# Will this change to a Trainium2 kernel pass its check?

The kernel runs 3 model parts in a row (fnetl, yuan, dsdec) on the 8 cores of one Trainium2 chip. It is written with Tile and Bass and kept as a source tree under src/, which a build step joins into one file. The check builds it, runs it in the instruction-level simulator with the race detector on, and compares the outputs with a reference. The source before the change passes.

## The change

~~~diff
--- a/src/dsdec/loads.py
+++ b/src/dsdec/loads.py
@@ -15,11 +15,9 @@
     return Load(place, kit.arena[place], kit.arena[place][:], kit.ins[name][:, :, :].rearrange("(k p) h e -> p k (h e)", k=KC))
 def first(kit):
     a, ins, out = kit.arena, kit.ins, []
-    for b in (2, 0, 1):
-        out += sequence(kit, b)
-    out += angles(kit) + [latent(kit, "WUK", "dsdec_w_uk"), latent(kit, "WUV", "dsdec_w_uv")]
-    out += layout.load(kit, "WQ3", "dsdec_w_q") + layout.load(kit, "WKV", "dsdec_w_kv")
-    return out + [Load("GCR", a["GCR"], a["GCR"][:, :], ins["dsdec_g_c"][:].unsqueeze(0).to_broadcast([3, 512]))]
+    out += sequence(kit, 2) + sequence(kit, 0) + angles(kit) + [latent(kit, "WUK", "dsdec_w_uk")]
+    out += layout.load(kit, "WQ3", "dsdec_w_q") + layout.load(kit, "WKV", "dsdec_w_kv") + sequence(kit, 1)
+    return out + [latent(kit, "WUV", "dsdec_w_uv"), Load("GCR", a["GCR"], a["GCR"][:, :], ins["dsdec_g_c"][:].unsqueeze(0).to_broadcast([3, 512]))]
 def rest(kit):
     a, ins = kit.arena, kit.ins
     out = layout.paired(layout.load(kit, "WG3", "dsdec_w_gate", 4), layout.load(kit, "WU3", "dsdec_w_up", 4))
--- a/src/fnetl/loads.py
+++ b/src/fnetl/loads.py
@@ -13,6 +13,6 @@
         for place, name in (("CD", "fnetl_cos_d"), ("SD", "fnetl_sin_d")):
             rows = ins[name][:, :].rearrange("(k p) f -> p k f", k=KP)
             out.append(Load(f"{place}{k}", a[place], a[place][:, k : k + 2, :], rows[:, k : k + 2, :]))
-    out += [constants.load_of(kit, "TABF", constants.tables())] + layout.load(kit, "WU1", "fnetl_w_m0up", 2)
+    out += layout.load(kit, "WU1", "fnetl_w_m0up", 2) + [constants.load_of(kit, "TABF", constants.tables())]
     return out + layout.load(kit, "WD1", "fnetl_w_m0down", 2)
 
--- a/src/fnetl/stage_ffn.py
+++ b/src/fnetl/stage_ffn.py
@@ -7,8 +7,7 @@
 GELU, ALU = mybir.ActivationFunctionType.Gelu_apprx_tanh, mybir.AluOpType
 ALL = 8 * HALF
 BIAS_BANK = 7
-EVEN_BANKS, AHEAD = (5, 6, 7, 0, 1, 2, 3, 4), 4
-FIRST_FOLDS = 4
+EVEN_BANKS, AHEAD = (5, 6, 7, 0, 1, 2, 3, 4), 6
 def residual(kit):
     nc, a, dve, pool = kit.nc, kit.arena, kit.dve, kit.pool
     both = a["STAT"][:, 0:KD]
@@ -83,25 +82,26 @@
 def even_up(kit):
     nc, a, pe, act, dve = kit.nc, kit.arena, kit.pe, kit.act, kit.dve
     with kit.section("fnetl_even_up") as s:
-        folds = FoldHalves(kit, ("WK", range(KD)), ("WQ", range(FIRST_FOLDS)))
-        up(kit, EVEN, (4, 5, 6, 7), lambda m: folds.steps(3))
-        kit.stream.feed(until="WV", after=(pe, 3))
+        folds = FoldHalves(kit, ("WK", range(KD)))
+        up(kit, EVEN, (4, 5, 6, 7), lambda m: folds.steps(2))
+        kit.stream.feed(until="WQ", after=(pe, 3))
         nc.scalar.preload_act_table_set(norm.TABLES)
         s.ends_all(pe, act)
         s.last()
         s.ends(pe, *a.get("IN1", "WU1"))
-        s.ends(act, *a.get("H1", "STAT", "WK", "WQ", "FOLD", "YGA"))
-        s.ends(dve, *a.get("YGA", "WK", "WQ", "FOLD"))
-def even_down_ahead(kit):
-    for m in range(0, AHEAD, 2):
+        s.ends(act, *a.get("H1", "STAT", "WK", "FOLD", "YGA"))
+        s.ends(dve, *a.get("YGA", "WK", "FOLD"))
+def even_down_ahead(kit, first, last):
+    for m in range(first, last, 2):
         pair = (m, m + 1)
-        down_products(kit, EVEN, pair, [kit.arena.bank(EVEN_BANKS[n], ALL) for n in pair])
+        kit.pe.tick(down_products(kit, EVEN, pair, [kit.arena.bank(EVEN_BANKS[n], ALL) for n in pair])[-1])
 def even_down(kit):
     a, pe, act, dve = kit.arena, kit.pe, kit.act, kit.dve
     with kit.section("fnetl_even_down") as s:
-        folds = FoldHalves(kit, ("WQ", range(FIRST_FOLDS, KD)))
-        down(kit, s, EVEN, EVEN_BANKS, made=AHEAD, meanwhile=lambda m: folds.steps(1))
-        kit.stream.feed(until="UP1:0", after=(pe, 2))
+        folds = FoldHalves(kit, ("WQ", range(KD)))
+        folds.steps(2)
+        down(kit, s, EVEN, EVEN_BANKS, made=AHEAD, meanwhile=lambda m: folds.steps(2))
+        kit.stream.feed(until="UP0:1", after=(pe, 1))
         s.ends_all(pe, act, dve)
         s.last()
         s.ends(pe, *a.get("H1", "WD1"))
--- a/src/fnetl/stage_norm.py
+++ b/src/fnetl/stage_norm.py
@@ -14,10 +14,10 @@
     with kit.section("fnetl_norm") as s:
         full = summed(kit, s, ODD, "SUM0", (0, 1))
         banks, sums = [[a.bank(bank, 4 * HALF)] for bank in (0, 1)], [a.bank(bank, HALF) for bank in (2, 3)]
-        count, rate = norm.centered(kit, full, banks, sums, vec(kit, "fnetl_g_b0"), tokens=HALF, meanwhile=lambda: stage_ffn.even_down_ahead(kit))
+        count, rate = norm.centered(kit, full, banks, sums, vec(kit, "fnetl_g_b0"), tokens=HALF, meanwhile=lambda: stage_ffn.even_down_ahead(kit, 0, 4))
         act.hold(nc.vector, count)
         dve.chain()
-        enter.run(kit, s, a["CV"][:, :, :HALF], rate, a.bank(4, HALF))
+        enter.run(kit, s, a["CV"][:, :, :HALF], rate, a.bank(4, HALF), lambda: stage_ffn.even_down_ahead(kit, 4, stage_ffn.AHEAD))
         s.last()
         s.ends(pe, *a.get("CB", "IDF", "X1R", "VB", "SQ", "SQ2", "ONES_B", "H1", "WD1"))
         s.ends(act, *a.get("VB", "VS", "CV", "SQ", "LNR", "Y0T", "EPS", "SQ2"))
--- a/src/fnetl/stage_rows.py
+++ b/src/fnetl/stage_rows.py
@@ -8,7 +8,7 @@
 def partial(kit):
     nc, a = kit.nc, kit.arena
     with kit.section("fnetl_dft") as s:
-        kit.stream.feed(until="TABF")
+        kit.stream.feed(until="WU1:0")
         rank = nc.scalar.partition_id()
         rows = kit.ins["fnetl_x"][bass.ds(rank // 2 * (2 * ROWS), 2 * ROWS), :].rearrange("(w p) f -> p w f", w=2)
         kit.stream.aside(nc.scalar, [constants.own_masks(kit, rank * 128), Load("XH", a["XH"], a["XH"][:], rows)], 0)
@@ -24,7 +24,7 @@
 def run(kit):
     nc, a, pe, act, dve, pool = kit.nc, kit.arena, kit.pe, kit.act, kit.dve, kit.pool
     with kit.section("fnetl_rows") as s:
-        kit.stream.feed(until="WU1:1", after=(pool, pool.tick(nc.gpsimd.nop())))
+        kit.stream.feed(until="TABF", after=(pool, pool.tick(nc.gpsimd.nop())))
         banks, full = dft.whole_sums(kit, s, lambda: constants.turn_vectors(kit, 5))
         count, rate = norm.centered(kit, full, banks, [a.bank(4, 80), a.bank(7, 80)], vec(kit, "fnetl_g_a0"), tokens=ROWS)
         act.hold(nc.vector, count)
--- a/src/yuan/enter.py
+++ b/src/yuan/enter.py
@@ -9,7 +9,7 @@
     dve.tick(nc.vector.tensor_tensor(cv, cv, norm.over(rate, KZ), MULT))
     dve.chain()
     return [dve.tick(nc.vector.tensor_tensor(out, cv, norm.along(vec(kit, "fnetl_b_b0"), ROWS), ADD)) for out in outs]
-def run(kit, s, cv, rate, total):
+def run(kit, s, cv, rate, total, meanwhile):
     nc, a, pe, act, dve = kit.nc, kit.arena, kit.pe, kit.act, kit.dve
     squares, z = a["SQ2"][:, 0:KZ, :], part_of(a["Y0T"][:], ODD)
     sent, made = scaled(kit, cv, rate, a["ZR"][:], z)
@@ -17,6 +17,7 @@
     dve.hold(nc.scalar, made)
     act.hold(nc.tensor, act.tick(nc.scalar.activation(squares, z, ACTF.Square)))
     pe.hold(nc.scalar, pe.tick(norm.column_sum(kit, total, squares)))
+    meanwhile()
     norm.inverse_rms(kit, total, ROWS, 1024, place=a["LNZ"])
     s.ends(act, a["LNZ"])
 
--- a/src/yuan/loads.py
+++ b/src/yuan/loads.py
@@ -8,7 +8,7 @@
         for c, name in enumerate(("yuan_cos", "yuan_sin"))
     ]
 def plan(kit):
-    out = layout.load(kit, "WK", "yuan_w_k") + layout.load(kit, "WQ", "yuan_w_q") + angles(kit)
+    out = layout.load(kit, "WK", "yuan_w_k") + angles(kit) + layout.load(kit, "WQ", "yuan_w_q")
     return out + layout.load(kit, "WV", "yuan_w_v") + gate_up(kit, 0)[:2] + layout.load(kit, "WO", "yuan_w_o")
 def gate_up(kit, half):
     gate, up = (layout.load(kit, f"{place}{half}", name, 2, 8 * half) for place, name in (("GATE", "yuan_w_gate"), ("UP", "yuan_w_up")))
~~~

## Review

Nothing has been printed yet apart from the change itself, which reorders weight loads in three plans and moves fold and product work in the fnetl stages. Which files make up the source tree, and where do the loads and the stream lie?

~~~text
$ wc -l src/*
     1 src/NAME
   206 src/build.py
    33 src/common/arena.py
    67 src/common/constants.py
    27 src/common/evacuate.py
    81 src/common/exchange.py
    15 src/common/fold.py
    19 src/common/kit.py
    14 src/common/layout.py
    13 src/common/lines.py
    53 src/common/norm.py
   170 src/common/plan.py
    33 src/common/section.py
    58 src/common/stream.py
    24 src/dsdec/config.py
    30 src/dsdec/loads.py
    42 src/dsdec/new_token.py
   117 src/dsdec/stage_attend.py
    46 src/dsdec/stage_cache.py
    82 src/dsdec/stage_ffn.py
    31 src/dsdec/stage_finish.py
    37 src/dsdec/stage_out.py
   109 src/dsdec/stage_queries.py
    23 src/fnetl/config.py
    84 src/fnetl/dft.py
    17 src/fnetl/loads.py
   109 src/fnetl/stage_ffn.py
    54 src/fnetl/stage_norm.py
    40 src/fnetl/stage_rows.py
     5 src/main.py
    94 src/schedule.py
   138 src/yuan/attend.py
    20 src/yuan/config.py
    21 src/yuan/enter.py
    19 src/yuan/loads.py
    36 src/yuan/prepare.py
    77 src/yuan/project.py
    23 src/yuan/stage_attention.py
    89 src/yuan/stage_ffn.py
    24 src/yuan/stage_finish.py
    37 src/yuan/stage_norm.py
  2218 total
~~~

The listing shows the tree, with src/common/stream.py at 58 lines. How does the stream feed loads, on which queues, and what does the until name with the after pair do to a load's waits?

~~~text
$ cat -n src/common/stream.py | sed -n '1,58p'
1	from collections import namedtuple
2	RING = 7
3	Load = namedtuple("Load", "key target dst src")
4	Ticket = namedtuple("Ticket", "section sem value")
5	def kilobytes(load):
6	    return load.dst.free_nbytes() / 1024
7	class Stream:
8	    def __init__(self, tc):
9	        self.nc = tc.nc
10	        self.sems = [tc.alloc_semaphore(f"stream_{i}") for i in range(RING)]
11	        self.counts = [0] * RING
12	        self.turn = 0
13	        self.section = None
14	        self.group = []
15	        self.pending, self.tickets = [], {}
16	        self.sides = [tc.alloc_semaphore(f"stream_side{i}") for i in range(2)]
17	    def enter(self, section):
18	        self.section, self.counts = section, [0] * RING
19	    def plan(self, *lists):
20	        for loads in lists:
21	            self.pending += loads
22	    def feed(self, size=None, *, until=None, after=None):
23	        if after:
24	            after[0].hold(self.nc.sync, after[1])
25	        if until:
26	            size = sum(map(kilobytes, self.pending[: 1 + max(i for i, x in enumerate(self.pending) if x.key == until)]))
27	        while self.pending and size >= kilobytes(self.pending[0]) - 0.01:
28	            load = self.pending.pop(0)
29	            size -= kilobytes(load)
30	            self.start(load)
31	    def aside(self, engine, loads, lane):
32	        for load in loads:
33	            engine.dma_start(load.dst, load.src).then_inc(self.sides[lane], 16)
34	        for load in loads:
35	            self.section.at(self.sides[lane], 16 * len(loads), (load.target,))
36	            self.tickets[load.key] = [Ticket(self.section, self.sides[lane], 16 * len(loads))]
37	    def start(self, load):
38	        engine = self.nc.sync
39	        if self.group and self.group[-1].key != load.key:
40	            self.close()
41	        i = self.turn % RING
42	        if not self.group and self.counts[i]:
43	            engine.wait_ge(self.sems[i], self.counts[i])
44	        engine.dma_start(load.dst, load.src).then_inc(self.sems[i], 16)
45	        self.counts[i] += 16
46	        self.group.append(load)
47	    def close(self):
48	        if self.group:
49	            i = self.turn % RING
50	            self.section.at(self.sems[i], self.counts[i], {id(load.target): load.target for load in self.group}.values())
51	            self.tickets.setdefault(self.group[0].key, []).append(Ticket(self.section, self.sems[i], self.counts[i]))
52	            self.group = []
53	            self.turn += 1
54	    def hold(self, engine, *keys):
55	        self.close()
56	        for ticket in (t for key in keys for t in self.tickets[key]):
57	            if ticket.section is self.section:
58	                engine.wait_ge(ticket.sem, ticket.value)
~~~

Lines 1 to 58 of src/common/stream.py show seven rotating semaphores fed on nc.sync in plan order, with a feed budget in kilobytes. A ticket is waited on only inside its own section, so the section ends carry the rest. How does src/schedule.py order the sections and the stream's plan?

~~~text
$ cat -n src/schedule.py | sed -n '1,80p'
1	from src.common.exchange import gather, scatter, scatter_rows, scatter_tokens, to_partner, to_root
2	from src.common.kit import Kit
3	from src.dsdec import config as dsdec_config
4	from src.dsdec import loads as dsdec_loads
5	from src.dsdec import stage_attend, stage_cache, stage_out, stage_queries
6	from src.dsdec import stage_ffn as dsdec_ffn
7	from src.dsdec import stage_finish as dsdec_finish
8	from src.fnetl import config as fnetl_config
9	from src.fnetl import loads as fnetl_loads
10	from src.fnetl import stage_ffn, stage_norm, stage_rows
11	from src.yuan import config as yuan_config
12	from src.yuan import loads as yuan_loads
13	from src.yuan import prepare, stage_attention, stage_finish
14	from src.yuan import stage_ffn as yuan_ffn
15	from src.yuan import stage_norm as yuan_norm
16	def spec():
17	    return {**fnetl_config.SPEC, **yuan_config.SPEC, **dsdec_config.SPEC}
18	def flat(t):
19	    return t[:].rearrange("p m t -> p (m t)")
20	def run(tc, ins, outs):
21	    kit = Kit(tc, ins, outs)
22	    kit.stream.plan(
23	        fnetl_loads.plan(kit), yuan_loads.plan(kit), yuan_loads.gate_up(kit, 0)[2:], yuan_loads.gate_up(kit, 1),
24	        yuan_loads.down(kit), dsdec_loads.first(kit), dsdec_loads.rest(kit),
25	    )
26	    fnetl(kit)
27	    yuan(kit)
28	    dsdec(kit)
29	    assert not kit.stream.pending, kit.stream.pending[0].key
30	def halves(kit, name):
31	    return (gather(flat(kit.arena[f"{name}{part}"]), kit.arena[f"IN{part}"][:]) for part in range(2))
32	def scatter_parts(kit):
33	    return (scatter(kit.arena[f"OUT{part}"][:], kit.arena[f"SUM{part}"][:]) for part in range(2))
34	def store(kit, engine, out, rows):
35	    for _ in kit.exchange.on_root([engine.engine]):
36	        engine.dma_start(out, rows)
37	def fnetl(kit):
38	    a, exchange = kit.arena, kit.exchange
39	    stage_rows.partial(kit)
40	    exchange.send(to_partner(lambda rank: a["PS"][:, 1 - rank % 2], a["PX"][:]))
41	    stage_rows.run(kit)
42	    exchange.send(*halves(kit, "X1B"))
43	    stage_ffn.odd(kit)
44	    with exchange.over(*a.get("SUM0", "GZ", "RATEZ", "SUME")):
45	        exchange.send(scatter(a["OUT0"][:], a["SUM0"][:]))
46	        stage_ffn.even_up(kit)
47	        prepare.turn_angles(kit, (2, 3))
48	        stage_norm.run(kit)
49	        exchange.send(gather(flat(a["ZR"]), a["GZ"][:]), gather(a["LNZ"][:, 40:80], a["RATEZ"][:]))
50	        stage_ffn.even_down(kit)
51	        exchange.send(scatter(a["OUT1"][:], a["SUME"][:]))
52	def yuan(kit):
53	    a, exchange, send = kit.arena, kit.exchange, kit.exchange.send
54	    with exchange.over(*a.get("SUM0", "SUM1", "IN0", "IN1", "RATE")):
55	        stage_attention.run(kit)
56	        send(*scatter_parts(kit))
57	        stage_norm.even(kit)
58	        yuan_norm.run(kit)
59	        exchange.start(*halves(kit, "H2T"), gather(a["LNR"][:, 80:120], a["RATE"][:]))
60	        stage_norm.even_scaled(kit)
61	        stage_norm.rows(kit, 3)
62	        exchange.arrive(1, block=True)
63	        yuan_ffn.first(kit)
64	        exchange.arrive()
65	    send(to_root(a["Y0R"][:80, :], a["Y0G"][:], lambda r: a["Y0G"][:, r, :]))
66	    store(kit, kit.nc.gpsimd, kit.outs[0][:, :].rearrange("(r p) f -> p r f", r=8), a["Y0G"][:])
67	    yuan_ffn.run(kit)
68	    last_rows = [gather(flat(a[f"P24{part}"]), a[f"GX{part}"][:]) for part in range(2)]
69	    rows = [scatter(a[f"OUT{part}"][:], a[f"IN{part}"][:]) for part in range(2)]
70	    send(*(x for pair in zip(last_rows, rows) for x in pair))
71	def dsdec(kit):
72	    nc, a, send = kit.nc, kit.arena, kit.exchange.send
73	    stage_cache.run(kit)
74	    stage_queries.first(kit)
75	    stage_queries.run(kit)
76	    send(scatter_tokens(a["QS"][:], a["GQ"][:]))
77	    stage_attend.run(kit)
78	    kit.tc.no_sync_barrier()
79	    send(*(scatter_rows(a["CTX"][32 * b : 32 * b + 16, :], a["GC"][8 * b : 8 * b + 8]) for b in range(3)))
80	    stage_out.run(kit)
~~~

The change rewrites even_up, even_down_ahead and even_down in src/fnetl/stage_ffn.py. Which lines set AHEAD, FIRST_FOLDS and the banks, and call the fold steps, in the source before the change?

~~~text
$ cat -n src/fnetl/stage_ffn.py | sed -n '1,80p'
1	from concourse import mybir
2	from src.common import constants, evacuate, norm
3	from src.common.constants import vec
4	from src.common.layout import cols
5	from src.fnetl.config import EVEN, HALF, KD, KF, ODD, ROWS, part_of
6	from src.yuan.prepare import FoldHalves
7	GELU, ALU = mybir.ActivationFunctionType.Gelu_apprx_tanh, mybir.AluOpType
8	ALL = 8 * HALF
9	BIAS_BANK = 7
10	EVEN_BANKS, AHEAD = (5, 6, 7, 0, 1, 2, 3, 4), 4
11	FIRST_FOLDS = 4
12	def residual(kit):
13	    nc, a, dve, pool = kit.nc, kit.arena, kit.dve, kit.pool
14	    both = a["STAT"][:, 0:KD]
15	    dve.hold(nc.gpsimd, dve.tick(nc.vector.tensor_tensor(both, vec(kit, "fnetl_b_a0"), vec(kit, "fnetl_b_m0down"), ALU.add)))
16	    for part in (ODD, EVEN):
17	        x, rate = a["X1R"][:, part], part_of(a["LNR"][:, 80 : 80 + ROWS], part)
18	        pool.tick(nc.gpsimd.tensor_tensor(x, part_of(a["CV"][:], part), norm.over(rate, KD), ALU.mult))
19	        pool.chain()
20	        pool.tick(nc.gpsimd.tensor_tensor(x, x, norm.along(both, HALF), ALU.add))
21	def bias_of(kit):
22	    return kit.arena["STAT"][:, KD : KD + KF]
23	def hidden_bias(kit):
24	    nc, a, pe, dve = kit.nc, kit.arena, kit.pe, kit.dve
25	    column, sums = vec(kit, "fnetl_b_a0"), a.bank(BIAS_BANK, KF)
26	    for m in range(KF):
27	        for k in range(KD):
28	            ins = nc.tensor.matmul(sums[:, m : m + 1], a["WU1"][:, k, cols(m)], column[:, k : k + 1], start=k == 0, stop=k == KD - 1)
29	    pe.hold(nc.vector, pe.tick(ins))
30	    return dve.tick(nc.vector.tensor_tensor(bias_of(kit), sums, vec(kit, "fnetl_b_m0up"), ALU.add))
31	def up(kit, part, banks, meanwhile=None):
32	    nc, a, pe, act = kit.nc, kit.arena, kit.pe, kit.act
33	    got, out = a[f"IN{part}"][:].rearrange("p r (k t) -> p r k t", k=KD), a["H1"][:, :, ALL * part : ALL * part + ALL]
34	    filled = []
35	    for m in range(KF):
36	        for k in range(KD):
37	            ins = nc.tensor.matmul(a.bank(banks[m], ALL), a["WU1"][:, k, cols(m)], got[:, :, k, :], start=k == 0, stop=k == KD - 1)
38	            if m == k == 0:
39	                pe.tick(ins)
40	        full = pe.tick(ins)
41	        if meanwhile:
42	            meanwhile(m)
43	        pe.hold(nc.scalar, full)
44	        filled.append(act.tick(nc.scalar.activation(out[:, m, :], a.bank(banks[m], ALL), GELU, bias=bias_of(kit)[:, m : m + 1])))
45	    return filled
46	def down_products(kit, part, blocks, outs, filled=None):
47	    nc, a = kit.nc, kit.arena
48	    hidden = a["H1"][:, :, ALL * part : ALL * part + ALL]
49	    for i, ks in enumerate((range(KF // 2), range(KF // 2, KF))):
50	        done = []
51	        if filled and blocks[0] == 0:
52	            kit.stream.hold(nc.tensor, f"WD1:{i}")
53	        for m, out in zip(blocks, outs):
54	            for k in ks:
55	                if filled and m == 0:
56	                    kit.act.hold(nc.tensor, filled[k])
57	                ins = nc.tensor.matmul(out, a["WD1"][:, k, cols(m)], hidden[:, k, :], start=k == 0, stop=k == KF - 1)
58	            done.append(ins)
59	    return done
60	def down(kit, s, part, banks, filled=None, made=0, meanwhile=None):
61	    def product(blocks, outs):
62	        return down_products(kit, part, blocks, outs, filled)
63	    evacuate.by_receiver(kit, s, KD, banks, product, per_part=KD, tokens=HALF, part=part, made=made, after_pair=meanwhile)
64	def odd(kit):
65	    nc, a, pe, act, dve, pool = kit.nc, kit.arena, kit.pe, kit.act, kit.dve, kit.pool
66	    with kit.section("fnetl_ffn") as s:
67	        residual(kit)
68	        s.ends(pool, a["X1R"])
69	        bias_done = hidden_bias(kit)
70	        constants.cast_tables_rest(kit)
71	        s.ends(dve, *a.get("TABF", "CB"))
72	        nc.scalar.preload_act_table(GELU)
73	        kit.stream.feed(until="CSN", after=(pe, 2))
74	        dve.hold(nc.tensor, bias_done)
75	        filled = up(kit, ODD, (0, 1, 2, 3))
76	        down(kit, s, ODD, (4, 5, 6, 7, 0, 1, 2, 3), filled)
77	        s.ends_all(pe, act, dve)
78	        s.last()
79	        s.ends(pool, *a.get("CV", "STAT", "LNR"))
80	        s.ends(pe, *a.get("IN0", "H1", "WU1", "WD1", "VECB"))
~~~

Lines 10 to 80 of src/fnetl/stage_ffn.py show EVEN_BANKS, AHEAD and FIRST_FOLDS. even_up feeds until WV after pe 3, which the change moves to WQ. How do FoldHalves and fold.steps wait for the loads and run on act and dve, in src/yuan/prepare.py?

~~~text
$ cat -n src/yuan/prepare.py | sed -n '1,36p'
1	from concourse import mybir
2	from src.yuan.config import KZ
3	ALU = mybir.AluOpType
4	RING = 4
5	class FoldHalves:
6	    def __init__(self, kit, *pieces):
7	        self.kit, self.todo, self.added = kit, [(place, k) for place, blocks in pieces for k in blocks], []
8	    def steps(self, count):
9	        kit, nc = self.kit, self.kit.nc
10	        for _ in range(min(count, len(self.todo))):
11	            (place, k), n = self.todo.pop(0), len(self.added)
12	            w, high = kit.arena[place], kit.arena["FOLD"][:, n % RING, :]
13	            if k == 0 or n == 0:
14	                kit.stream.hold(nc.scalar, place)
15	            if n >= RING:
16	                kit.dve.hold(nc.scalar, self.added[n - RING])
17	            low, high_gain = (kit.arena["YGA"][:, at : at + 1] for at in (k, k + KZ))
18	            kit.act.hold(nc.vector, kit.act.tick(nc.scalar.mul(high, w[:, k + KZ, :], high_gain)))
19	            self.added.append(kit.dve.tick(nc.vector.scalar_tensor_tensor(w[:, k, :], w[:, k, :], low, high, ALU.mult, ALU.add)))
20	def turn_angles(kit, banks):
21	    nc, a, pe, dve = kit.nc, kit.arena, kit.pe, kit.dve
22	    with kit.section("yuan_angles") as s:
23	        turned = []
24	        for c, bank in enumerate(banks):
25	            out = a.bank(bank, 320)
26	            for i in range(4):
27	                for half in (slice(0, 64), slice(64, 128)):
28	                    ins = nc.tensor.matmul(out[half, 80 * i : 80 * i + 80], a["CSN"][:, c, i, :], a["CB"][:80, :80], start=True, stop=True)
29	            turned.append((out, pe.tick(ins)))
30	        for (out, count), place in zip(turned, a.get("COS2", "SIN2")):
31	            pe.hold(nc.vector, count)
32	            dve.tick(nc.vector.tensor_copy(place[:], out))
33	        s.last()
34	        s.ends(pe, *a.get("CSN", "CB"))
35	        s.ends(dve, *a.get("COS2", "SIN2"))
36	        s.ends_all(pe, dve)
~~~

prepare.py lines 5 to 19 show one fold per step and no drain of what is left in todo, so the number of after_pair calls decides whether eight WQ folds occur. How often does by_receiver in src/common/evacuate.py call after_pair, and how does it use made?

~~~text
$ cat -n src/common/evacuate.py | sed -n '1,27p'
1	from src.common import fold
2	def by_receiver(kit, s, blocks, banks, product, *, per_part, tokens, part=0, made=0, after_pair=None, after_part=None):
3	    nc, a, pe = kit.nc, kit.arena, kit.pe
4	    left = []
5	    for first in range(0, blocks, 2):
6	        pair, outs = (first, first + 1), []
7	        for m in pair:
8	            if m >= len(banks):
9	                line, count = left[m - len(banks)]
10	                line.hold(nc.tensor, count)
11	            outs.append(a.bank(banks[m % len(banks)], 8 * tokens))
12	        full = [pe.tick(ins) for ins in product(pair, outs)] if first >= made else [0, 0]
13	        for m, out, count in zip(pair, outs, full):
14	            line, engine = (kit.dve, nc.vector) if m % 2 else (kit.act, nc.scalar)
15	            copy = nc.vector.tensor_copy if m % 2 else nc.scalar.copy
16	            if count:
17	                pe.hold(engine, count)
18	            to = fold.part_view(kit, part + m // per_part, per_part)
19	            left.append((line, line.tick(copy(to[:, :, m % per_part, :], out.rearrange("p (s t) -> p s t", s=8)))))
20	        if after_pair:
21	            after_pair(first)
22	        if first % per_part == per_part - 2:
23	            whole = part + first // per_part
24	            s.ends(kit.act, a[f"OUT{whole}"])
25	            s.ends(kit.dve, a[f"OUT{whole}"])
26	            if after_part:
27	                after_part(whole)
~~~

evacuate.py lines 5 to 21 call after_pair once per pair, and skip products and pe waits for pairs below made. Under the change products four and five go to banks 1 and 2 during fnetl_norm; which instructions in src/common/norm.py read those banks, and where does meanwhile stand?

~~~text
$ cat -n src/common/norm.py | sed -n '1,53p'
1	from concourse import mybir
2	ACTF, ALU = mybir.ActivationFunctionType, mybir.AluOpType
3	TABLES = "natural_log_exp_and_others"
4	def over(ap, blocks):
5	    return ap.unsqueeze(1).to_broadcast([ap.shape[0], blocks, ap.shape[1]])
6	def along(ap, tokens):
7	    return ap.unsqueeze(2).to_broadcast([ap.shape[0], ap.shape[1], tokens])
8	def column_sum(kit, total, src, *, first=True, last=True):
9	    blocks = src.shape[1]
10	    for m in range(blocks):
11	        ins = kit.nc.tensor.matmul(total, kit.arena["ONES_B"][:], src[:, m, :], start=first and m == 0, stop=last and m == blocks - 1)
12	    return ins
13	def inverse_rms(kit, total, tokens, width, rows=128, place=None):
14	    nc, act, lnr = kit.nc, kit.act, place or kit.arena["LNR"]
15	    second = lnr.shape[1] // 2
16	    log, rate = lnr[:rows, :tokens], lnr[:rows, second : second + tokens]
17	    act.tick(nc.scalar.activation(log, total, ACTF.Ln, bias=kit.arena["EPS"][:rows], scale=1.0 / width))
18	    act.chain()
19	    return act.tick(nc.scalar.activation(rate, log, ACTF.Exp, scale=-0.5)), rate
20	def centered(kit, full, banks, sums, gain, *, tokens, width=1024, places=("VB", "VS", "CV", "SQ"), rates=None, meanwhile=None):
21	    nc, a, pe, act, dve = kit.nc, kit.arena, kit.pe, kit.act, kit.dve
22	    vb, vs, cv, sq = a.get(*places)
23	    half = lambda t, h: t[:, 4 * h : 4 * h + 4, :tokens]
24	    def out(line, copy, to, h):
25	        step = 4 // len(banks[h])
26	        for i, bank in enumerate(banks[h]):
27	            at = 4 * h + step * i
28	            ins = copy(to[:, at : at + step, :tokens], bank.rearrange("p (m t) -> p m t", m=step))
29	        return line.tick(ins)
30	    pe.hold(nc.scalar, full[0])
31	    low = out(act, nc.scalar.copy, vb, 0)
32	    moved = out(act, nc.scalar.copy, vs, 0)
33	    pe.hold(nc.vector, full[1])
34	    high = out(dve, nc.vector.tensor_copy, vb, 1)
35	    out(dve, nc.vector.tensor_copy, vs, 1)
36	    act.hold(nc.tensor, low)
37	    column_sum(kit, sums[0], half(vb, 0), last=False)
38	    dve.hold(nc.tensor, high)
39	    pe.hold(nc.vector, pe.tick(column_sum(kit, sums[0], half(vb, 1), first=False)))
40	    act.hold(nc.vector, moved)
41	    dve.chain()
42	    for h in range(2):
43	        minus = nc.vector.scalar_tensor_tensor(half(cv, h), over(sums[0], 4), -1.0 / width, half(vs, h), ALU.mult, ALU.add)
44	        dve.hold(nc.scalar, dve.tick(minus))
45	        act.hold(nc.tensor, act.tick(nc.scalar.activation(half(sq, h), half(cv, h), ACTF.Square)))
46	        ins = column_sum(kit, sums[1], half(sq, h), first=h == 0, last=h == 1)
47	    pe.hold(nc.scalar, pe.tick(ins))
48	    if meanwhile:
49	        meanwhile()
50	    for h in range(2):
51	        act.hold(nc.vector, act.n - 1 + h)
52	        dve.tick(nc.vector.tensor_tensor(half(cv, h), half(cv, h), along(gain[:, 4 * h : 4 * h + 4], tokens), ALU.mult))
53	    return inverse_rms(kit, sums[1], tokens, width, place=rates)
~~~

norm.py lines 30 to 47 show bank reads by scalar and vector ending before the second squares which the tensor engine waits on. The lines of fnetl_norm in the change put the sums in banks 2 and 3 and the total in bank 4, so banks 1 and 2 are read only by steps the tensor engine has already waited on by norm.py lines 39 to 47. Which sections feed or hold which keys from the reordered plan?

~~~text
$ grep -rnE 'stream\.|\.feed\(|exchange\.over|block=True|barrier|\.tickets' src
src/schedule.py:22:    kit.stream.plan(
src/schedule.py:29:    assert not kit.stream.pending, kit.stream.pending[0].key
src/schedule.py:44:    with exchange.over(*a.get("SUM0", "GZ", "RATEZ", "SUME")):
src/schedule.py:54:    with exchange.over(*a.get("SUM0", "SUM1", "IN0", "IN1", "RATE")):
src/schedule.py:62:        exchange.arrive(1, block=True)
src/schedule.py:78:    kit.tc.no_sync_barrier()
src/schedule.py:84:    with kit.exchange.over(*a.get("GO0", "GO1", "Y1G"), *(part.dst for part in sums)):
src/common/section.py:10:        self.kit.stream.enter(self)
src/common/section.py:27:        self.kit.stream.close()
src/common/stream.py:15:        self.pending, self.tickets = [], {}
src/common/stream.py:36:            self.tickets[load.key] = [Ticket(self.section, self.sides[lane], 16 * len(loads))]
src/common/stream.py:51:            self.tickets.setdefault(self.group[0].key, []).append(Ticket(self.section, self.sems[i], self.counts[i]))
src/common/stream.py:56:        for ticket in (t for key in keys for t in self.tickets[key]):
src/common/constants.py:41:    kit.stream.aside(engine, loads, 1)
src/common/constants.py:52:    kit.stream.hold(nc.vector, "MASKS")
src/common/constants.py:60:    kit.stream.hold(nc.tensor, "VECR")
src/common/exchange.py:34:        with self.tc.collective(replica_groups=CORES, shared_outs=outs, sems=len(outs), alternate_barrier_sems=rooted) as cc:
src/common/exchange.py:48:        self.tc.no_sync_barrier()
src/common/exchange.py:54:        self.tc.no_sync_barrier()
src/fnetl/stage_rows.py:11:        kit.stream.feed(until="TABF")
src/fnetl/stage_rows.py:14:        kit.stream.aside(nc.scalar, [constants.own_masks(kit, rank * 128), Load("XH", a["XH"], a["XH"][:], rows)], 0)
src/fnetl/stage_rows.py:27:        kit.stream.feed(until="WU1:1", after=(pool, pool.tick(nc.gpsimd.nop())))
src/fnetl/stage_ffn.py:52:            kit.stream.hold(nc.tensor, f"WD1:{i}")
src/fnetl/stage_ffn.py:73:        kit.stream.feed(until="CSN", after=(pe, 2))
src/fnetl/stage_ffn.py:88:        kit.stream.feed(until="WV", after=(pe, 3))
src/fnetl/stage_ffn.py:104:        kit.stream.feed(until="UP1:0", after=(pe, 2))
src/fnetl/dft.py:12:    kit.stream.hold(nc.tensor, "CT")
src/fnetl/dft.py:27:    nc, a, pe, act, dve, hold = kit.nc, kit.arena, kit.pe, kit.act, kit.dve, kit.stream.hold
src/dsdec/stage_cache.py:22:            kit.stream.feed(**fed, after=(pe, pe.n))
src/dsdec/stage_attend.py:96:        kit.stream.feed(until="WD3", after=(kit.pool, kit.pool.tick(nc.gpsimd.nop())))
src/yuan/stage_ffn.py:39:        kit.stream.feed(until="GCR")
src/yuan/stage_ffn.py:42:        kit.stream.hold(nc.tensor, "GATE1:1", "UP1:1")
src/yuan/stage_ffn.py:62:        kit.stream.feed(until="WU3:0", after=(pe, full))
src/yuan/stage_ffn.py:83:        kit.stream.hold(nc.tensor, "WDN")
src/yuan/prepare.py:14:                kit.stream.hold(nc.scalar, place)
~~~

The grep listed the feeds: stage_rows.py lines 11 and 27, stage_ffn.py lines 73 to 104, stage_cache.py 22, yuan/stage_ffn.py 39 and 62, stage_attend.py 96; of these calls the diff edits stage_rows.py 11 and 27 and src/fnetl/stage_ffn.py 88 and 104. even_down now stops at UP0:1 instead of UP1:0; does src/yuan/stage_ffn.py hold GATE1:0 and UP1:0 where they are now fed?

~~~text
$ cat -n src/yuan/stage_ffn.py | sed -n '1,80p'
1	from concourse import mybir
2	from src.common import evacuate, norm
3	from src.common.layout import cols
4	from src.yuan.config import FT, KD, LATE, ROWS, T
5	SILU, MULT = mybir.ActivationFunctionType.Silu, mybir.AluOpType.mult
6	BANKS = ((0, 1), (2, 3), (4, 5), (6, 7))
7	SHORT = FT[-1][1]
8	def outputs(kit, m):
9	    count, up_from = FT[m][1], 64 if FT[m][1] <= 64 else 0
10	    gate, up = (kit.arena.bank(bank, T) for bank in BANKS[m % 4])
11	    return gate[:count, :], up[up_from : up_from + count, :]
12	def products(kit, m, *quarters):
13	    a, (first, count), per = kit.arena, FT[m], KD // 4
14	    for quarter in quarters:
15	        half, at = quarter // 2, per * (quarter % 2)
16	        got = a[f"IN{half}"][:].rearrange("p r (k t) -> p r k t", k=KD // 2)
17	        for k in range(at, at + per):
18	            for out, name in zip(outputs(kit, m), ("GATE", "UP")):
19	                ins = kit.nc.tensor.matmul(
20	                    out, a[f"{name}{half}"][:, k, first : first + count], got[:, :, k, :],
21	                    start=quarter == 0 and k == 0, stop=quarter == 3 and k == at + per - 1,
22	                )
23	    return ins
24	def first(kit):
25	    pe = kit.pe
26	    with kit.section("yuan_ffn_first") as s:
27	        kit.pool.hold(kit.nc.sync, kit.pool.tick(kit.nc.gpsimd.nop()))
28	        for m in range(4):
29	            ins = products(kit, m, 0, 1)
30	        pe.hold(kit.nc.gpsimd, pe.tick(ins))
31	        kit.pool.tick(kit.nc.gpsimd.nop())
32	        s.last()
33	        s.ends(pe, *kit.arena.get("IN0", "GATE0", "UP0"))
34	        s.ends_all(pe)
35	def run(kit):
36	    nc, a, pe, act, dve = kit.nc, kit.arena, kit.pe, kit.act, kit.dve
37	    with kit.section("yuan_ffn") as s:
38	        made = []
39	        kit.stream.feed(until="GCR")
40	        for m in range(4):
41	            products(kit, m, 2)
42	        kit.stream.hold(nc.tensor, "GATE1:1", "UP1:1")
43	        for m, (_, count) in enumerate(FT):
44	            if m >= 4:
45	                dve.hold(nc.tensor, made[m - 4])
46	                products(kit, m, 0, 1, 2)
47	            full = pe.tick(products(kit, m, 3))
48	            (gate, up), scaled, gated = outputs(kit, m), a["GT"][:count, m % 2], a["SG"][:count, m % 2, :]
49	            pe.hold(nc.vector, full)
50	            rate = a["RATE"][:count].rearrange("p r t -> p (r t)")
51	            over = dve.tick(nc.vector.tensor_tensor(scaled[:, 0, :], gate, rate, MULT))
52	            dve.tick(nc.vector.tensor_tensor(scaled[:, 1, :], up, rate, MULT))
53	            dve.hold(nc.scalar, over)
54	            act.hold(nc.vector, act.tick(nc.scalar.activation(gated, scaled[:, 0, :], SILU)))
55	            dve.chain()
56	            if m == len(FT) - 1:
57	                nc.vector.tensor_tensor(a["HID"][64 : 64 + count, m, :], gated, scaled[:, 1, :], MULT)
58	            made.append(dve.tick(nc.vector.tensor_tensor(a["HID"][:count, m, :], gated, scaled[:, 1, :], MULT)))
59	        s.ends(act, a["GT"])
60	        s.ends(dve, *a.get("GT", "RATE"))
61	        s.ends(pe, *a.get("IN0", "IN1", "GATE0", "UP0", "GATE1", "UP1"))
62	        kit.stream.feed(until="WU3:0", after=(pe, full))
63	        nc.scalar.preload_act_table_set(norm.TABLES)
64	        def product(blocks, outs):
65	            for m, out in zip(blocks, outs):
66	                for k in range(len(FT) - 1):
67	                    if m == 0:
68	                        dve.hold(nc.tensor, made[k])
69	                    nc.tensor.matmul(out, a["WDN"][:, k, cols(m)], a["HID"][:, k, :], start=k == 0, stop=False)
70	            if blocks[0] == 0:
71	                dve.hold(nc.tensor, made[-1])
72	            return [
73	                nc.tensor.matmul(out, a["WDN"][half, len(FT) - 1, cols(m)], a["HID"][half, len(FT) - 1, :], start=False, stop=True)
74	                for half, m, out in zip((slice(0, SHORT), slice(64, 64 + SHORT)), blocks, outs)
75	            ]
76	        def last_rows(part):
77	            act.hold(nc.vector)
78	            dve.chain()
79	            late = a[f"OUT{part}"][:, 7, :].rearrange("p (m t) -> p m t", m=8)[:, :, LATE:]
80	            dve.tick(nc.vector.tensor_tensor(a[f"P24{part}"][:], late, a["XM"][:, 8 * part : 8 * part + 8, :], mybir.AluOpType.add))
~~~

yuan/stage_ffn.py line 41 reads quarter 2 of GATE1 and UP1, and line 42 holds GATE1:1 and UP1:1 alone, after that; no hold on GATE1:0 or UP1:0 stands there, though line 39 would now feed them. In which order does src/yuan/loads.py plan GATE and UP pieces, and does UP0:1 stand ahead of GATE1:0?

~~~text
$ cat -n src/yuan/loads.py | sed -n '1,19p'
1	from src.common import layout
2	from src.common.stream import Load
3	from src.yuan.config import HID
4	def angles(kit):
5	    csn = kit.arena["CSN"]
6	    return [
7	        Load("CSN", csn, csn[:, c], kit.ins[name][:, :].rearrange("(i p) e -> p i e", i=4))
8	        for c, name in enumerate(("yuan_cos", "yuan_sin"))
9	    ]
10	def plan(kit):
11	    out = layout.load(kit, "WK", "yuan_w_k") + layout.load(kit, "WQ", "yuan_w_q") + angles(kit)
12	    return out + layout.load(kit, "WV", "yuan_w_v") + gate_up(kit, 0)[:2] + layout.load(kit, "WO", "yuan_w_o")
13	def gate_up(kit, half):
14	    gate, up = (layout.load(kit, f"{place}{half}", name, 2, 8 * half) for place, name in (("GATE", "yuan_w_gate"), ("UP", "yuan_w_up")))
15	    return layout.paired(gate, up)
16	def down(kit):
17	    wd, src = kit.arena["WDN"], kit.ins["yuan_w_down"]
18	    out = [Load("WDN", wd, wd[:, k, :], src[128 * k : 128 * k + 128, :]) for k in range(5)]
19	    return out + [Load("WDN", wd, wd[at : at + HID - 640, 5, :], src[640:HID, :]) for at in (0, 64)]
~~~

The plan puts gate_up(0) pieces in two slices around WO, then gate_up(1) and down, each gate_up passed through layout.paired. Does src/common/layout.py make the order GATE:0, UP:0, GATE:1, UP:1, and which blocks of a weight does each piece fill?

~~~text
$ cat -n src/common/layout.py | sed -n '1,14p'
1	from src.common.stream import Load
2	def cols(block):
3	    return slice(128 * block, 128 * block + 128)
4	def load(kit, place, name, pieces=1, first=0):
5	    a, src = kit.arena[place], kit.ins[name]
6	    blocks = a.shape[1]
7	    whole, step = src[:, :].rearrange("(k p) f -> p k f", p=128), blocks // pieces
8	    keys = [f"{place}:{i}" for i in range(pieces)] if pieces > 1 else [place]
9	    return [
10	        Load(key, a, a[:, i : i + step, :], whole[:, first + i : first + i + step, :])
11	        for key, i in zip(keys, range(0, blocks, step))
12	    ]
13	def paired(first, second):
14	    return [one for pair in zip(first, second) for one in pair]
~~~

layout.py lines 4 to 14, with yuan/loads.py 10-15 and schedule.py 23, give the order GATE0:1, UP0:1, GATE1:0, UP1:0, GATE1:1, UP1:1, each piece being half of the k blocks, so stopping at UP0:1 leaves GATE1:0 and UP1:0 for line 39 of yuan_ffn. What remains is the unheld read of GATE1 and UP1.

## Verdict

1. Change: even_down's feed stops at UP0:1 instead of UP1:0. The plan order (yuan/loads.py 10-15, schedule.py 23, layout.py 13) is GATE0:1, UP0:1, GATE1:0, UP1:0, GATE1:1, UP1:1. The grep of feeds over src shows the next one at yuan/stage_ffn.py 39, so GATE1:0 and UP1:0 are now issued inside yuan_ffn.
2. Before: both pieces were loaded in fnetl_even_down. stream.close listed their counts in that section, so its end carried the wait for later sections.
3. Now: line 41 multiplies quarter 2, blocks 0 to 3 of GATE1 and UP1, the :0 pieces. The hold at line 42 comes later and names GATE1:1 and UP1:1. No hold in the printed lines puts these tensor reads after the DMA writes of the same bytes that line 39 now issues. This weighs most and fires.
4. Banks 1 and 2 for products 4 and 5: norm.py 39-47 makes the tensor engine wait for squares that follow the reads of banks 0 to 2. Closed.
5. Folds: even_up makes 4 x 2 of WK, even_down 2 + 4 x 2 capped at 8 of WQ (evacuate.py 20, prepare.py 10); WQ is loaded in an earlier section. Closed.

Forecast: data race.

## The check

~~~text
tile_stack_fnetl_yuan_dsdec.py: 39 modules, 2051 lines
E   concourse.bass_interp.WorkerRaceCondition: Worker process crashed during simulation: 8 (exit code 1)
E   Worker 8 raised bass_rust.RaceCondition: Single-core race (core 7)
E   READ(timed_kernel/GATE1_108) without proper synchronization with prior op WRITE(timed_kernel/GATE1_108) that updates stream_1 to 64, but this READ only waited on stream_1 >= 48. The prior op is SDMA packets on HWDGE queue of SP (qSPDynamicHW) engines 0,1,2,3,4,5,6,7,8,9,10,11,12,13,14,15 (#24 on engine 0).
E   Prior Instruction I-2014 :  SP DMACopy wait:S[stream_1]>=48 out=[dt.bfloat16@timed_kernel/GATE1_108_set:[[5504, 128], [688, 4], [1, 688]]] in=[dt.bfloat16@yuan_w_gate_set+704512:[[688, 128], [88064, 4], [1, 688]]] queue=qSPDynamicHW mode=Copy oob_is_err=True cce_op=AluOpType.bypass single_packet=False ant_dge_precooked=True  update:S[stream_1]+=16 layer=timed_kernel
E   Current Instruction I-2053 :  PE Matmult wait:S[DMAHOSTGEN2_88]>=64 out=[dt.float32@bank0_set:[[512, 128], [1, 320]]] in=[dt.bfloat16@timed_kernel/IN1_708_set:[[2560, 128], [320, 8], [1, 40]], dt.bfloat16@timed_kernel/GATE1_108_set:[[5504, 128], [1, 128]]] start_tensor_calc=False stop_tensor_calc=False tile_size=(128, 128) tile_position=(0, 0)  layer=timed_kernel
E   Prior WRITE AP: PhysicalAccessPattern(ap=[[5504, 128], [688, 4], [1, 688]], offset=0, dtype=dt.bfloat16, dynamic_ap_info=None, memref='timed_kernel/GATE1_108', memsetref='timed_kernel/GATE1_108_set', shape_register=None, bass_ap=None)
E   Current READ AP: PhysicalAccessPattern(ap=[[5504, 128], [1, 128]], offset=0, dtype=dt.bfloat16, dynamic_ap_info=None, memref='timed_kernel/GATE1_108', memsetref='timed_kernel/GATE1_108_set', shape_register=None, bass_ap=None)
E   Shadow view of prior WRITE:953
E   Shadow view of current READ:1009
E   Prior Instruction Traceback:
E     File "test_sim_stack_fnetl_yuan_dsdec.py", line 1161, in test_tile_stack_fnetl_yuan_dsdec
E       _rtest()
E     File "test_sim_stack_fnetl_yuan_dsdec.py", line 867, in test_tile_stack_fnetl_yuan_dsdec
E       _ret = tile_stack_fnetl_yuan_dsdec_kernel(tc, ins, outs)
E     File "src/main.py:5, in tile_stack_fnetl_yuan_dsdec_kernel
E       schedule__run(tc, ins, outs)
E     File "src/schedule.py:27, in schedule__run
E       schedule__yuan(kit)
E     File "src/schedule.py:67, in schedule__yuan
E       yuan_stage_ffn__run(kit)
E     File "src/yuan/stage_ffn.py:39, in yuan_stage_ffn__run
E       kit.stream.feed(until="GCR")
E     File "src/common/stream.py:30, in feed
E       self.start(load)
E     File "src/common/stream.py:44, in start
E       engine.dma_start(load.dst, load.src).then_inc(self.sems[i], 16)
E   Current Instruction Traceback:
E     File "test_sim_stack_fnetl_yuan_dsdec.py", line 1161, in test_tile_stack_fnetl_yuan_dsdec
E       _rtest()
E     File "test_sim_stack_fnetl_yuan_dsdec.py", line 867, in test_tile_stack_fnetl_yuan_dsdec
E       _ret = tile_stack_fnetl_yuan_dsdec_kernel(tc, ins, outs)
E     File "src/main.py:5, in tile_stack_fnetl_yuan_dsdec_kernel
E       schedule__run(tc, ins, outs)
E     File "src/schedule.py:27, in schedule__run
E       schedule__yuan(kit)
E     File "src/schedule.py:67, in schedule__yuan
E       yuan_stage_ffn__run(kit)
E     File "src/yuan/stage_ffn.py:41, in yuan_stage_ffn__run
E       yuan_stage_ffn__products(kit, m, 2)
E     File "src/yuan/stage_ffn.py:19, in yuan_stage_ffn__products
E       ins = kit.nc.tensor.matmul(
E   caused by RuntimeError: in instruction I-2053: OpDebugInfo(OpDebugInfoData { op_name: None, tensorizer_id: None, filename: Some("tile_stack_fnetl_yuan_dsdec.py"), lineno: Some(1842), bass_funcname: Some("yuan_stage_ffn__products"), kernel_name: Some("test_tile_stack_fnetl_yuan_dsdec:timed_kernel"), 
1 failed
~~~

## Finding the cause

Core 7 reported GATE1 written by the DMA of stream.py line 44, fed at yuan/stage_ffn.py line 39, and read by the matmul of line 19 called from line 41. Does the kernel pass once the tensor engine holds GATE1:0 and UP1:0 ahead of line 41?

The message names DMA I-2014, which writes GATE1 and raises stream_1 to 64, and matmul I-2053, which reads GATE1 after a wait that covers stream_1 only to 48. The change moved even_down's feed from UP1:0 to UP0:1, so GATE1:0 and UP1:0 now stay pending until yuan/stage_ffn.py line 39 feeds them inside yuan_ffn. Line 41 then multiplies quarter 2, blocks 0 to 3 of GATE1 and UP1, while line 42 holds GATE1:1 and UP1:1 afterwards. When both pieces came from fnetl_even_down, the section's done counts made Tile add the waits. Inside one body Tile adds none (02-tile.md line 118), so nothing orders the tensor engine after these two loads.

~~~diff
--- a/src/yuan/stage_ffn.py
+++ b/src/yuan/stage_ffn.py
@@ -37,6 +37,7 @@
     with kit.section("yuan_ffn") as s:
         made = []
         kit.stream.feed(until="GCR")
+        kit.stream.hold(nc.tensor, "GATE1:0", "UP1:0")
         for m in range(4):
             products(kit, m, 2)
         kit.stream.hold(nc.tensor, "GATE1:1", "UP1:1")
~~~

The check likely passes. The tensor engine waits for the counts of GATE1:0 and UP1:0 in yuan_ffn before quarter 2, which orders the reported read and the matching UP1 read; the later hold on the :1 pieces stays as it is, and the moved feeds remain.

~~~text
tile_stack_fnetl_yuan_dsdec.py: 39 modules, 2052 lines
Relative error of output 0 in the simulator: 3.311e-03
Relative error of output 1 in the simulator: 6.543e-03
Relative error of output 2 in the simulator: 7.509e-03
1 passed
~~~

## Why

The change ends the feed of even_down in src/fnetl/stage_ffn.py at UP0:1 instead of UP1:0. GATE1:0 and UP1:0 therefore stay pending until line 39 of src/yuan/stage_ffn.py issues them inside yuan_ffn. Line 41 reads both pieces on the tensor engine, and the hold on GATE1:1 and UP1:1 comes after it at line 42. On core 7 the race detector reported a matmul reading GATE1 with stream_1 waited on to 48, where the load raises it to 64. Adding one hold on GATE1:0 and UP1:0 before line 41 let the kernel pass; the failing message names GATE1, so the runs do not isolate UP1. With these two pieces loaded in the earlier section fnetl_even_down the kernel passed without a hold on them, while with both loaded in the reading section it failed without one and passed with it.

Read before the verdict: src/common/stream.py:1-58, src/schedule.py:1-80, src/fnetl/stage_ffn.py:1-80, src/yuan/prepare.py:1-36, src/common/evacuate.py:1-27, src/common/norm.py:1-53, src/yuan/stage_ffn.py:1-80, src/yuan/loads.py:1-19, src/common/layout.py:1-14.
